# Will this change to a Trainium2 kernel pass its check?

The kernel runs 3 model parts in a row (gte, moonl, ernie) on the 8 cores of one Trainium2 chip. It is written with Tile and Bass and kept as a source tree under src/, which a build step joins into one file. The check builds it, runs it in the instruction-level simulator with the race detector on, and compares the outputs with a reference. The source before the change passes.

## The change

~~~diff
--- a/src/ernie/attn.py
+++ b/src/ernie/attn.py
@@ -7,6 +7,7 @@
     return k.bank.f32(b, COLS * n).rearrange("p (t c) -> p t c", c=COLS)
 def pe(k):
     pe, e, s = k.nc.tensor, k.e, k.s
+    landed(k, pe, "vc")
     pe.wait_ge(s.er, 3)
     pe.wait_ge(s.kev_d, 9)
     pe.wait_ge(s.kev_a, 8)
@@ -25,7 +26,6 @@
     for part, (_, _, n) in enumerate(PARTS):
         pe.matmul(bank(k, part), k.c.ones[:COLS, :], spread(e.dg[:], 1, n), start=False, stop=True, skip_group_check=True).then_inc(s.emp, 1)
     pe.matmul(new, k.c.ones[:COLS, :], e.dg[:], start=False, stop=True, skip_group_check=True).then_inc(s.emp, 1)
-    landed(k, pe, "vc")
     pe.wait_ge(s.ew, 2)
     for t in range(NK):
         last = pe.matmul(k.bank.f32(0, COLS), k.c.ones[:], e.pT[:, t, :], start=t == 0, stop=t == NK - 1)
~~~

## Review

The diff moves landed(k, pe, "vc") in src/ernie/attn.py from before the ew wait to the top of pe. This read of the file is to show what the tensor engine runs between the two places, and which other engines wait on it there.

~~~text
$ cat -n src/ernie/attn.py | sed -n '1,80p'
1	from src.common.isa import ACT, ALU, AX, spread
2	from src.common.stream import landed
3	from src.ernie.config import COLS, NK, SCALE, SEQ, SPLIT
4	PARTS = ((3, 0, SPLIT), (4, SPLIT, NK - SPLIT))
5	def bank(k, part):
6	    b, _, n = PARTS[part]
7	    return k.bank.f32(b, COLS * n).rearrange("p (t c) -> p t c", c=COLS)
8	def pe(k):
9	    pe, e, s = k.nc.tensor, k.e, k.s
10	    pe.wait_ge(s.er, 3)
11	    pe.wait_ge(s.kev_d, 9)
12	    pe.wait_ge(s.kev_a, 8)
13	    new = k.bank.f32(5, COLS)
14	    for j in range(SEQ):
15	        q = e.eq6[:, 0:8, j]
16	        pe.matmul(new[:, 8 * j : 8 * j + 8], e.eq6[:, 8, j : j + 1].to_broadcast([128, 128]), q, start=j == 0, stop=j == SEQ - 1)
17	    for part, (_, first, n) in enumerate(PARTS):
18	        for t in range(n):
19	            for j in range(SEQ):
20	                last = pe.matmul(bank(k, part)[:, t, 8 * j : 8 * j + 8], e.kT[:, 11 * j + first + t, :], e.eq6[:, 0:8, j], start=t == 0 and j == 0, stop=t == n - 1 and j == SEQ - 1)
21	        last.then_inc(s.es, 1)
22	    pe.wait_ge(s.em, 4)
23	    pe.transpose(k.bank.f32(6, 128, rows=(0, COLS)), e.m1[:], k.c.id_f[:]).then_inc(s.emp, 1)
24	    pe.wait_ge(s.em, 6)
25	    for part, (_, _, n) in enumerate(PARTS):
26	        pe.matmul(bank(k, part), k.c.ones[:COLS, :], spread(e.dg[:], 1, n), start=False, stop=True, skip_group_check=True).then_inc(s.emp, 1)
27	    pe.matmul(new, k.c.ones[:COLS, :], e.dg[:], start=False, stop=True, skip_group_check=True).then_inc(s.emp, 1)
28	    landed(k, pe, "vc")
29	    pe.wait_ge(s.ew, 2)
30	    for t in range(NK):
31	        last = pe.matmul(k.bank.f32(0, COLS), k.c.ones[:], e.pT[:, t, :], start=t == 0, stop=t == NK - 1)
32	    last.then_inc(s.ev, 1)
33	    for j in range(SEQ):
34	        for t in range(NK):
35	            last = pe.matmul(k.bank.f32(1, COLS)[:, 8 * j : 8 * j + 8], e.vc[:, j, t, :], e.pT[:, t, 8 * j : 8 * j + 8], start=t == 0, stop=t == NK - 1)
36	    last.then_inc(s.ev, 1)
37	def act(k):
38	    act, e, s = k.nc.scalar, k.e, k.s
39	    for part, (_, first, n) in enumerate(PARTS):
40	        act.wait_ge(s.emp, 2 + part)
41	        act.activation(e.pT[:, first : first + n, :], bank(k, part), ACT.Exp, scale=SCALE).then_inc(s.ew, 1)
42	    act.wait_ge(s.emp, 4)
43	    act.activation(e.pn[:], k.bank.f32(5, COLS), ACT.Exp, scale=SCALE).then_inc(s.ew, 1)
44	def dve(k):
45	    dve, e, s = k.nc.vector, k.e, k.s
46	    for part, dst in enumerate((e.m1, e.m2)):
47	        dve.wait_ge(s.es, part + 1)
48	        dve.tensor_reduce(dst[:], bank(k, part).rearrange("p t c -> p c t"), axis=AX.X, op=ALU.max).then_inc(s.em, 1)
49	    dve.wait_ge(s.em, 1)
50	    dve.tensor_tensor(e.m1[:], e.m1[:], k.bank.f32(5, COLS), op=ALU.max).then_inc(s.em, 1)
51	    dve.wait_ge(s.em, 3)
52	    dve.tensor_tensor(e.m1[:], e.m1[:], e.m2[:], op=ALU.max).then_inc(s.em, 1)
53	    dve.wait_ge(s.emp, 1)
54	    dve.tensor_reduce(e.m3[:], k.bank.f32(6, 128, rows=(0, COLS)), axis=AX.X, op=ALU.max).then_inc(s.em, 1)
55	    dve.wait_ge(s.em, 5)
56	    dve.tensor_scalar(e.dg[:], k.c.id[:COLS, :COLS], e.m3[:], -1.0, op0=ALU.mult, op1=ALU.mult).then_inc(s.em, 1)
57	    groups = lambda ap: ap.rearrange("p (j g) -> p j g", g=8)
58	    dve.wait_ge(s.ew, 3)
59	    dve.tensor_tensor(groups(e.pvn[:]), groups(e.pn[:]), spread(e.qk[:, 9, :], 2, 8), op=ALU.mult).then_inc(s.en, 1)
60	    dve.wait_ge(s.ev, 1)
61	    dve.tensor_tensor(e.tot[:], k.bank.f32(0, COLS), e.pn[:], op=ALU.add).then_inc(s.en, 1)
62	    dve.wait_ge(s.en, 2)
63	    dve.reciprocal(e.tot[:], e.tot[:]).then_inc(s.en, 1)
64	    dve.wait_ge(s.ev, 2)
65	    dve.tensor_tensor(e.pvn[:], k.bank.f32(1, COLS), e.pvn[:], op=ALU.add).then_inc(s.en, 1)
66	    dve.wait_ge(s.en, 4)
67	    dve.tensor_tensor(e.emix[:], e.pvn[:], e.tot[:], op=ALU.mult).then_inc(s.en, 1)
~~~

The diff calls landed with the name vc, and nothing printed so far defines it. This search over src is to show where landed is defined, where it is called, and where the name vc is used.

~~~text
$ grep -rnE 'landed|"vc"|\bvc\b' src
src/gte/turn.py:2:from src.common.stream import landed
src/gte/turn.py:20:        landed(k, pe, f"x{ORDER[n]}")
src/gte/turn.py:43:    landed(k, pe, "xo")
src/gte/turn.py:82:    landed(k, nc.gpsimd, "cos")
src/gte/turn.py:84:    landed(k, nc.gpsimd, "sin")
src/gte/mlp.py:4:from src.common.stream import landed
src/gte/mlp.py:12:        landed(k, pe, name)
src/gte/qkv.py:3:from src.common.stream import landed
src/gte/qkv.py:32:    landed(k, pe, "wv")
src/gte/qkv.py:33:    landed(k, pe, "bv")
src/gte/qkv.py:80:    landed(k, pool, name)
src/gte/oproj.py:4:from src.common.stream import landed
src/gte/oproj.py:11:    landed(k, pe, "gwo")
src/ernie/mlp.py:4:from src.common.stream import landed
src/ernie/mlp.py:9:        landed(k, pe, name)
src/ernie/attn.py:2:from src.common.stream import landed
src/ernie/attn.py:28:    landed(k, pe, "vc")
src/ernie/attn.py:35:            last = pe.matmul(k.bank.f32(1, COLS)[:, 8 * j : 8 * j + 8], e.vc[:, j, t, :], e.pT[:, t, 8 * j : 8 * j + 8], start=t == 0, stop=t == NK - 1)
src/ernie/plan.py:7:CACHE = stack(W3, W3 + 34 * KB, ("kT", (P, 66, 128), BF), ("vc", (P, 6, 11, 128), BF))
src/ernie/loads.py:11:    return cache(k, "vc", k.e.vc, "ernie_v_past")
src/ernie/qkv.py:5:from src.common.stream import landed
src/ernie/qkv.py:20:        landed(k, pe, name)
src/ernie/oproj.py:6:from src.common.stream import landed
src/ernie/oproj.py:11:    landed(k, pe, "ewo")
src/ernie/keys.py:1:from src.common.stream import landed
src/ernie/keys.py:7:    landed(k, pe, "kc")
src/moonl/proj.py:6:from src.common.stream import landed
src/moonl/proj.py:9:    landed(k, pe, "mwkv")
src/moonl/mlp.py:4:from src.common.stream import landed
src/moonl/mlp.py:9:        landed(k, pe, name)
src/moonl/reorder.py:1:from src.common.stream import landed
src/moonl/reorder.py:4:    landed(k, pool, "mwq")
src/moonl/lift.py:2:from src.common.stream import landed
src/moonl/lift.py:9:    landed(k, pe, "mlift")
src/moonl/inp.py:5:from src.common.stream import landed
src/moonl/inp.py:33:    landed(k, pool, "mtab")
src/moonl/oproj.py:6:from src.common.stream import landed
src/moonl/oproj.py:12:    landed(k, pe, "mwo")
src/common/stream.py:23:def landed(k, engine, name):
~~~

The read showed that wait vc now precedes the score matmuls on which dve's em and act's ew increments depend; the search put landed at src/common/stream.py:23. This read is to show which semaphore and count landed waits for, and whether loads themselves wait for earlier engine work.

~~~text
$ cat -n src/common/stream.py | sed -n '1,60p'
1	from src.common.sems import RING
2	WINDOW = 6
3	def load(name, dst, src):
4	    return (name, dst, src)
5	def gate(sem, count):
6	    return (None, sem, count)
7	def places(items):
8	    at = {}
9	    for i, (name, _, _) in enumerate(x for x in items if x[0]):
10	        at.setdefault(name, []).append(i)
11	    return at
12	def issue(k, items, i=0, window=WINDOW):
13	    sp, ring = k.nc.sync, k.s.ring
14	    for name, a, b in items:
15	        if name is None:
16	            sp.wait_ge(a, b)
17	            continue
18	        for j in (i - RING, i - window):
19	            if j >= 0 and (j == i - window or window < RING):
20	                sp.wait_ge(ring[j % RING], 16 * (j // RING + 1))
21	        sp.dma_start(a, b).then_inc(ring[i % RING], 16)
22	        i += 1
23	def landed(k, engine, name):
24	    for i in k.at[name][-RING:]:
25	        engine.wait_ge(k.s.ring[i % RING], 16 * (i // RING + 1))
26	def pieces(name, dst, src, tiles):
27	    n = dst.shape[1]
28	    return [load(name, dst[:, t : min(t + tiles, n)], src[:, t : min(t + tiles, n)]) for t in range(0, n, tiles)]
29	def by_row(k, name):
30	    return k.ins[name][:, :].rearrange("(t p) n -> p t n", p=128)
~~~

The search put the vc load at src/ernie/loads.py:11, through a function cache with tile k.e.vc. This read is to show which loads exist in that file.

~~~text
$ cat -n src/ernie/loads.py | sed -n '1,60p'
1	from concourse import bass
2	from src.common.stream import by_row, load, pieces
3	def cache(k, name, dst, source):
4	    half = k.pid % 2
5	    src = k.ins[source][:, :, :, :].rearrange("(i c x) h (p t) d -> c x h i p t d", c=4, x=2, p=128)[bass.ds(k.pid // 2, 1)].squeeze(0)
6	    return [load(name, dst[:, 3 * j + i], src[bass.ds(core, 1), bass.ds(half, 1), i].squeeze(0).squeeze(0))
7	            for j, core in enumerate((half, 1 - half)) for i in range(3)]
8	def keys(k):
9	    return cache(k, "kc", k.e.kc, "ernie_k_past")
10	def values(k):
11	    return cache(k, "vc", k.e.vc, "ernie_v_past")
12	def small(k):
13	    e = k.e
14	    return pieces("ewk", e.ewk[:], by_row(k, "ernie_w_k"), 8) + pieces("ewv", e.ewv[:], by_row(k, "ernie_w_v"), 8) + pieces("ewd", e.ewd[:], by_row(k, "ernie_w_down"), 3)
15	def queries(k):
16	    return pieces("ewq", k.e.ewq[:], by_row(k, "ernie_w_q"), 2)
17	def out_w(k):
18	    return pieces("ewo", k.e.ewo[:], by_row(k, "ernie_w_o"), 2)
19	def gate_w(k):
20	    return pieces("ewg", k.e.ewg[:], by_row(k, "ernie_w_gate"), 4)
21	def up_w(k):
22	    return pieces("ewu", k.e.ewu[:], by_row(k, "ernie_w_up"), 4)
~~~

The earlier search showed the name vc at its load, its plan and its use, not the order of the loads. This search over src is to show where attn.pe and the load functions are scheduled against each other.

~~~text
$ grep -rnE 'attn|loads|stream\.|order\(|schedule' src
src/main.py:1:from src import schedule
src/main.py:6:    schedule.run(tc, ins, outs)
src/gte/turn.py:4:from src.gte.loads import ORDER
src/schedule.py:5:from src.ernie import attn as e_attn
src/schedule.py:7:from src.ernie import loads as e_loads
src/schedule.py:12:from src.gte import attn as g_attn
src/schedule.py:13:from src.gte import loads as g_loads
src/schedule.py:20:from src.moonl import attn as m_attn
src/schedule.py:23:from src.moonl import loads as m_loads
src/schedule.py:30:def loads(k):
src/schedule.py:31:    s, gate = k.s, stream.gate
src/schedule.py:32:    values = e_loads.values(k)
src/schedule.py:33:    items = g_loads.own(k) + g_loads.up_w(k) + g_loads.down_w(k) + m_loads.queries(k)
src/schedule.py:34:    items += [gate(s.s_mix, 2 * SENT)] + m_loads.latent(k)
src/schedule.py:35:    items += [gate(s.s_x1, 3 * SENT)] + m_loads.out_w(k) + m_loads.gate_up_w(k)
src/schedule.py:36:    items += [gate(s.s_part, 3 * SENT), gate(s.dn, 4)] + e_loads.keys(k)
src/schedule.py:37:    items += [gate(s.s_lat, 4 * SENT)] + m_loads.down_w(k) + e_loads.small(k) + e_loads.gate_w(k)
src/schedule.py:39:    items += [gate(s.s_h2, 3 * SENT)] + e_loads.queries(k)
src/schedule.py:40:    items += [gate(s.kev_a, 8), gate(s.kev_d, 9)] + e_loads.out_w(k)
src/schedule.py:41:    items += [gate(s.s_mpart, 3 * SENT), gate(s.s_y, SENT)] + e_loads.up_w(k)
src/schedule.py:45:    first = g_loads.inputs(k) + g_loads.out_w(k) + g_loads.gate_w(k)
src/schedule.py:46:    stream.issue(k, first, window=sems.RING)
src/schedule.py:48:    rest = loads(k)
src/schedule.py:49:    k.at = stream.places(first + rest)
src/schedule.py:50:    stream.issue(k, rest, len(first))
src/schedule.py:63:    consts.pool_loads(k)
src/schedule.py:65:    g_attn.pool(k)
src/schedule.py:75:    m_attn.pool(k)
src/schedule.py:95:    g_attn.pe(k, k.ga)
src/schedule.py:105:    m_attn.pe(k, k.ma)
src/schedule.py:110:    e_attn.pe(k)
src/schedule.py:115:    consts.act_loads(k)
src/schedule.py:132:    e_attn.act(k)
src/schedule.py:155:    e_attn.dve(k)
src/schedule.py:164:    k.ga, k.ma = g_attn.describe(k), m_attn.describe(k)
src/common/consts.py:27:def act_loads(k):
src/common/consts.py:36:def pool_loads(k):
~~~

The results showed that vc comes from e_loads.values and that src/schedule.py:30-50 puts gates into the same sync queue, but lines 38 and 42-44 were not printed. This read is to show behind which gates vc sits.

~~~text
$ cat -n src/schedule.py | sed -n '28,106p'
28	from src.moonl import reorder as m_reorder
29	from src.moonl import rows as m_rows
30	def loads(k):
31	    s, gate = k.s, stream.gate
32	    values = e_loads.values(k)
33	    items = g_loads.own(k) + g_loads.up_w(k) + g_loads.down_w(k) + m_loads.queries(k)
34	    items += [gate(s.s_mix, 2 * SENT)] + m_loads.latent(k)
35	    items += [gate(s.s_x1, 3 * SENT)] + m_loads.out_w(k) + m_loads.gate_up_w(k)
36	    items += [gate(s.s_part, 3 * SENT), gate(s.dn, 4)] + e_loads.keys(k)
37	    items += [gate(s.s_lat, 4 * SENT)] + m_loads.down_w(k) + e_loads.small(k) + e_loads.gate_w(k)
38	    items += [gate(s.s_mmix, SENT)] + values
39	    items += [gate(s.s_h2, 3 * SENT)] + e_loads.queries(k)
40	    items += [gate(s.kev_a, 8), gate(s.kev_d, 9)] + e_loads.out_w(k)
41	    items += [gate(s.s_mpart, 3 * SENT), gate(s.s_y, SENT)] + e_loads.up_w(k)
42	    return items
43	def sp(k):
44	    nc, s = k.nc, k.s
45	    first = g_loads.inputs(k) + g_loads.out_w(k) + g_loads.gate_w(k)
46	    stream.issue(k, first, window=sems.RING)
47	    k.pid = nc.sync.partition_id()
48	    rest = loads(k)
49	    k.at = stream.places(first + rest)
50	    stream.issue(k, rest, len(first))
51	    for arrived, n, done in ((s.l0, 2, s.done0), (s.l1, 4, s.done1)):
52	        nc.sync.wait_ge(s.rw, n)
53	        nc.sync.wait_ge(arrived, FIRST_GOT)
54	        nc.sync.nop().then_inc(done, 1)
55	def pool(k):
56	    nc, s = k.nc, k.s
57	    consts.pool(k)
58	    g_qkv.pool_fill(k)
59	    g_qkv.pool(k, k.g.wkh, k.g.wk, "wk")
60	    g_turn.pool(k)
61	    g_qkv.pool(k, k.g.wqh, k.g.wq, "wq")
62	    exchange.hello(k)
63	    consts.pool_loads(k)
64	    attention.pool(k, k.ga)
65	    g_attn.pool(k)
66	    g_oproj.pool(k)
67	    m_reorder.pool(k)
68	    g_mlp.pool(k)
69	    m_inp.pool(k)
70	    m_proj.pool(k)
71	    m_lift.pool(k)
72	    g_rows.pool(k)
73	    attention.pool(k, k.ma)
74	    e_mlp.clear(k)
75	    m_attn.pool(k)
76	    m_oproj.pool(k)
77	    m_mlp.pool(k)
78	    m_rows.pool(k)
79	    e_oproj.pool(k)
80	    e_mlp.pool(k)
81	    for sem, sends in ((s.s_mpart, 3), (s.s_y, 1), (s.sent, 7)):
82	        nc.gpsimd.wait_ge(sem, sends * SENT)
83	def pe(k):
84	    k.pid_pe = k.nc.tensor.partition_id()
85	    k.nc.tensor.wait_ge(k.s.ones, 1)
86	    warm.keep(k, 6, 7)
87	    g_turn.pe(k, (0, 1, 2))
88	    g_turn.pe_biases(k)
89	    g_qkv.pe(k, 0)
90	    g_turn.pe(k, (3, 4))
91	    g_turn.pe_tables(k)
92	    g_qkv.pe(k, 1)
93	    g_qkv.pe(k, 2)
94	    g_qkv.pe_values(k)
95	    g_attn.pe(k, k.ga)
96	    g_turn.pe_own(k)
97	    params.pe(k)
98	    g_oproj.pe(k)
99	    g_mlp.pe(k)
100	    m_inp.pe(k)
101	    m_proj.pe(k)
102	    g_rows.pe(k)
103	    e_keys.pe(k)
104	    m_lift.pe(k)
105	    m_attn.pe(k, k.ma)
106	    m_oproj.pe(k)
~~~

The landed function waits on ring[i % RING] with counts from the load's position, but RING's value was not shown. This search is to show RING and every place in src that touches the ring semaphores or k.at.

~~~text
$ grep -rnE 'RING|\bring\b|k\.at\b|SENT =|kev_a|kev_d|s_y\b' src
src/ernie/attn.py:11:    pe.wait_ge(s.kev_d, 9)
src/ernie/attn.py:12:    pe.wait_ge(s.kev_a, 8)
src/ernie/keys.py:13:            pe.wait_ge(s.kev_a if g % 2 else s.kev_d, g // 2 - 1)
src/ernie/keys.py:23:    take(k, k.nc.scalar, k.nc.scalar.copy, k.s.kev_a, 1)
src/ernie/keys.py:25:    take(k, k.nc.vector, k.nc.vector.tensor_copy, k.s.kev_d, 0)
src/moonl/mlp.py:39:    exchange.to_partner(k, k.e.x6[:, 1], k.e.x6[:, 0], k.s.xy, k.s.s_y)
src/schedule.py:40:    items += [gate(s.kev_a, 8), gate(s.kev_d, 9)] + e_loads.out_w(k)
src/schedule.py:41:    items += [gate(s.s_mpart, 3 * SENT), gate(s.s_y, SENT)] + e_loads.up_w(k)
src/schedule.py:46:    stream.issue(k, first, window=sems.RING)
src/schedule.py:49:    k.at = stream.places(first + rest)
src/schedule.py:81:    for sem, sends in ((s.s_mpart, 3), (s.s_y, 1), (s.sent, 7)):
src/common/stream.py:1:from src.common.sems import RING
src/common/stream.py:13:    sp, ring = k.nc.sync, k.s.ring
src/common/stream.py:18:        for j in (i - RING, i - window):
src/common/stream.py:19:            if j >= 0 and (j == i - window or window < RING):
src/common/stream.py:20:                sp.wait_ge(ring[j % RING], 16 * (j // RING + 1))
src/common/stream.py:21:        sp.dma_start(a, b).then_inc(ring[i % RING], 16)
src/common/stream.py:24:    for i in k.at[name][-RING:]:
src/common/stream.py:25:        engine.wait_ge(k.s.ring[i % RING], 16 * (i // RING + 1))
src/common/exchange.py:3:SENT = 16
src/common/sems.py:2:RING = 12
src/common/sems.py:10:    "kp", "kev_a", "kev_d", "eq", "er", "erp", "es", "em", "emp", "ew", "ev", "en", "eo", "er2", "er3", "ex", "eg", "eh", "ed", "ef", "ey",
src/common/sems.py:13:    "s_mix", "s_x1", "s_part", "s_lat", "s_mmix", "s_h2", "s_mpart", "s_y",
src/common/sems.py:18:    s.ring = [tc.alloc_semaphore(f"ring{i}") for i in range(RING)]
~~~

The lines showed vc behind gate s_mmix at schedule.py:38 and ahead of queries behind s_h2 at line 39, and RING is 12. Which stages run between m_oproj.pe at line 106 and e_attn.pe at line 110, and what does act run before e_attn.act?

~~~text
$ cat -n src/schedule.py | sed -n '106,175p'
106	    m_oproj.pe(k)
107	    m_mlp.pe(k)
108	    m_rows.pe(k)
109	    e_qkv.pe(k)
110	    e_attn.pe(k)
111	    e_oproj.pe(k)
112	    e_mlp.pe(k)
113	    e_mlp.finish_pe(k)
114	def act(k):
115	    consts.act_loads(k)
116	    k.nc.scalar.preload_act_table_set("natural_log_exp_and_others")
117	    g_turn.act(k)
118	    g_qkv.act(k)
119	    attention.act(k, k.ga)
120	    g_turn.act_own(k)
121	    g_oproj.act(k)
122	    g_mlp.act(k)
123	    m_inp.act(k)
124	    m_proj.act(k)
125	    e_keys.act(k)
126	    m_lift.act(k)
127	    attention.act(k, k.ma)
128	    m_oproj.act(k)
129	    m_mlp.act(k)
130	    m_rows.act(k)
131	    e_qkv.act(k)
132	    e_attn.act(k)
133	    e_oproj.act(k)
134	    e_mlp.act(k)
135	    e_mlp.finish_act(k)
136	def dve(k):
137	    k.pid_dve = k.nc.vector.partition_id()
138	    g_turn.dve(k)
139	    g_qkv.dve(k)
140	    attention.dve(k, k.ga)
141	    params.dve(k)
142	    g_oproj.dve(k)
143	    g_mlp.dve(k)
144	    m_inp.dve(k)
145	    m_proj.dve(k)
146	    g_rows.dve(k)
147	    e_keys.dve(k)
148	    m_lift.dve(k)
149	    attention.dve(k, k.ma)
150	    m_oproj.dve(k)
151	    m_mlp.dve(k)
152	    m_rows.dve(k)
153	    e_qkv.dve(k)
154	    m_rows.dve_land(k)
155	    e_attn.dve(k)
156	    e_oproj.dve(k)
157	    e_mlp.dve(k)
158	    e_mlp.finish_dve(k)
159	def run(tc, ins, outs):
160	    nc = tc.nc
161	    k = SimpleNamespace(tc=tc, nc=nc, ins=ins, outs=outs, s=sems.make(tc), bank=arena.Banks(nc), tables=consts.tables(nc))
162	    k.c, k.g, k.m, k.e = (arena.place(nc, p) for p in (consts.PLAN, g_plan.PLAN, m_plan.PLAN, e_plan.PLAN))
163	    s = k.s
164	    k.ga, k.ma = g_attn.describe(k), m_attn.describe(k)
165	    placed = [t[:] for part in (k.c, k.g, k.m, k.e) for t in vars(part).values()] + [k.bank.all[:]]
166	    rows = {s.done0: k.g.land0[:], s.done1: k.m.land1[:]}
167	    done = {(sem, 1): [t] for sem, t in rows.items()} | {(s.done2, 2): [t for t in placed if all(t.tensor.name != r.tensor.name for r in rows.values())]}
168	    with tc.tile_critical(name="layers", done=done):
169	        for program in (sp, pool, pe, act, dve):
170	            program(k)
171	    out = outs[0][:, :].rearrange("(j r) d -> j r d", r=8)
172	    with tc.If(k.pid == 0):
173	        nc.sync.dma_start(out[16:80], k.g.land0[0:64])
174	        nc.sync.dma_start(out[0:16], k.g.land0[64:80])
175	        nc.sync.dma_start(outs[1][:, :].rearrange("(i r) d -> i r d", r=8), k.m.land1[:])
~~~

The earlier search showed landed at src/ernie/qkv.py:20 on the tensor engine. Loads named ewq stand behind vc in the sync queue. This read is to ask whether the tensor engine already waits for ewq there before attention, and who increments er.

~~~text
$ cat -n src/ernie/qkv.py | sed -n '1,60p'
1	from src.common.consts import col
2	from src.common.exchange import GOT
3	from src.common.isa import ACT, ALU, cast, spread
4	from src.common.norms import act_rstd
5	from src.common.stream import landed
6	def act(k):
7	    act, e, s = k.nc.scalar, k.e, k.s
8	    act.wait_ge(s.y3, 1)
9	    act.wait_ge(s.xy, GOT)
10	    act.activation(e.esq[:], e.x6[:], ACT.Square).then_inc(s.nq, 1)
11	    act.wait_ge(s.ns, 7)
12	    act_rstd(k, k.bank.f32(0, 6), 1024, k.c.eps[:, 1:2], 4, e.ers[:])
13	def pe(k):
14	    pe, e, s = k.nc.tensor, k.e, k.s
15	    pe.wait_ge(s.nq, 5)
16	    for t in range(8):
17	        last = pe.matmul(k.bank.f32(0, 6).rearrange("p (s n) -> p s n", s=2), k.c.ones[:], e.esq[:, :, t, :], start=t == 0, stop=t == 7)
18	    last.then_inc(s.ns, 1)
19	    for name in ("ewk", "ewv", "ewq"):
20	        landed(k, pe, name)
21	    pe.wait_ge(s.no, 6)
22	    ps = k.bank.f32(1, 60).rearrange("p (j s n) -> p j s n", j=10, s=2)
23	    for j in range(10):
24	        w, first = ((e.ewq, 128 * j), (e.ewk, 0), (e.ewv, 0))[max(0, j - 7)]
25	        for t in range(8):
26	            last = pe.matmul(ps[:, j], w[:, t, first : first + 128], e.eh6[:, :, t, :], start=t == 0, stop=t == 7)
27	    last.then_inc(s.eq, 1)
28	    pe.wait_ge(s.er, 1)
29	    pe.matmul(k.bank.f32(2, 54), k.c.swap_f[:], e.qk[:, 0:9].rearrange("p j n -> p (j n)"), start=True, stop=True).then_inc(s.erp, 1)
30	def dve(k):
31	    dve, e, s = k.nc.vector, k.e, k.s
32	    dve.wait_ge(s.y3, 1)
33	    dve.wait_ge(s.xy, GOT)
34	    dve.tensor_tensor(e.exg[:], e.x6[:], spread(cast(col(k, "ernie_g_a"), 3), 1, 2), op=ALU.mult).then_inc(s.ng, 1)
35	    dve.wait_ge(s.ng, 5)
36	    dve.wait_ge(s.nr, 5)
37	    dve.tensor_tensor(e.eh6[:], e.exg[:], spread(e.ers[:].rearrange("p (s n) -> p s n", s=2), 2, 8), op=ALU.mult).then_inc(s.no, 1)
38	    dve.wait_ge(s.eq, 1)
39	    dve.tensor_copy(e.qk[:].rearrange("p j n -> p (j n)"), k.bank.f32(1, 60)).then_inc(s.er, 1)
40	    dve.wait_ge(s.er, 1)
41	    dve.tensor_scalar(e.et[:], e.qk[:, 0:9], k.c.ecs[:, 0:1], None, op0=ALU.mult).then_inc(s.er, 1)
42	    dve.wait_ge(s.er, 2)
43	    dve.wait_ge(s.erp, 1)
44	    dve.scalar_tensor_tensor(e.eq6[:].rearrange("p j n -> p (j n)"), k.bank.f32(2, 54), k.c.ecs[:, 1:2], e.et[:].rearrange("p j n -> p (j n)"), op0=ALU.mult, op1=ALU.add).then_inc(s.er, 1)
~~~

The search for landed also listed src/gte/turn.py:20, a tensor-engine wait on the same ring, run from schedule.py:87 and 90. This read is to show how matmuls there depend on other engines.

~~~text
$ cat -n src/gte/turn.py | sed -n '1,60p'
1	from src.common.isa import ALU, spread
2	from src.common.stream import landed
3	from src.common import warm
4	from src.gte.loads import ORDER
5	WARM = (2, 2, 1, 0, 0)
6	def place(engine_copy, dst, src, tile):
7	    for part in range(2):
8	        col = (128 * tile - 128 + 64 * part) % 640
9	        out = dst[:, :, col : col + 64].rearrange("p t (r j) -> p t r j", r=8)
10	        last = engine_copy(out, src[:, :, 64 * part : 64 * part + 64].rearrange("p t (j r) -> p t r j", r=8))
11	    return last
12	def x_bank(k, n):
13	    return k.bank.all[:, 1024 * (n % 2) : 1024 * (n % 2) + 1024].rearrange("p (b n) -> p b n", b=2)[:, :, 0:384].rearrange("p b (t n) -> p b t n", t=3)
14	def table_bank(k, j):
15	    return k.bank.bf(2 + j, 640)
16	def pe(k, tiles):
17	    pe, g, s = k.nc.tensor, k.g, k.s
18	    pe.wait_ge(s.boot, 17)
19	    for n in tiles:
20	        landed(k, pe, f"x{ORDER[n]}")
21	        if n >= 2:
22	            pe.wait_ge(s.xt_a if n % 2 else s.xt_d, n // 2)
23	        for t in range(6):
24	            last = pe.matmul(x_bank(k, n)[:, t // 3, t % 3, :], g.x[:, ORDER[n], t::6], k.c.id[:], start=True, stop=True)
25	        last.then_inc(s.xp, 1)
26	        warm.keep(k, WARM[n], 5)
27	def pe_biases(k):
28	    pe, s = k.nc.tensor, k.s
29	    pe.wait_ge(s.par_in, 64)
30	    for part in range(2):
31	        last = pe.transpose(k.bank.bf(4, 2, at=2 * part), k.c.b_rows[:, 128 * part : 128 * part + 128], k.c.id[:2, :2])
32	    last.then_inc(s.csp, 1)
33	def pe_tables(k):
34	    pe, g, s = k.nc.tensor, k.g, k.s
35	    pe.wait_ge(s.xt_a, 2)
36	    pe.wait_ge(s.cs4, 3)
37	    for j in range(2):
38	        for tile in range(5):
39	            last = pe.transpose(table_bank(k, j)[:, 128 * tile : 128 * tile + 128], g.cs4[:, tile, j, :], k.c.id[:])
40	        last.then_inc(s.csp, 1)
41	def pe_own(k):
42	    pe, g, s = k.nc.tensor, k.g, k.s
43	    landed(k, pe, "xo")
44	    pe.wait_ge(s.dg, 8)
45	    for t in range(6):
46	        last = pe.transpose(k.bank.bf(1, 480)[:, 80 * t : 80 * t + 80], g.xo[:, t * 128 : t * 128 + 128], k.c.id[:80, :80])
47	    last.then_inc(s.own, 1)
48	def evacuate(k, engine_copy, engine, n, sem):
49	    engine.wait_ge(k.s.xp, n + 1)
50	    for b in range(2):
51	        last = place(engine_copy, k.g.xT[:, 3 * b : 3 * b + 3], x_bank(k, n)[:, b], ORDER[n])
52	    last.then_inc(sem, 1)
53	def table(k, engine_copy, engine, j, dst):
54	    engine.wait_ge(k.s.csp, j + 2)
55	    for tile in range(5):
56	        last = place(engine_copy, dst[:].unsqueeze(1), table_bank(k, j)[:, 128 * tile : 128 * tile + 128].unsqueeze(1), tile)
57	    last.then_inc(k.s.tab, 1)
58	def dve(k):
59	    nc, c, s = k.nc, k.c, k.s
60	    nc.vector.wait_ge(s.boot, 16)
~~~

Gate s_mmix stands before vc and gates s_mix, s_x1, s_part, dn, s_lat before it, all in schedule.py:34-38. This search is to show which stage sends or increments each, and whether any of them is fed by Ernie attention's es, em, emp or ew.

~~~text
$ grep -rnE 's\.(s_mmix|s_mix|s_x1|s_part|s_lat|s_h2|dn|es|emp|em|ew|ev)\b' src
src/gte/mlp.py:37:    dve.wait_ge(s.dn, 4)
src/gte/mlp.py:44:        exchange.to_die(k, [(x, g.psum[:, x - 1], g.part[:, x - 1], arrived)], s.s_part)
src/gte/attn.py:47:        exchange.to_all(k, k.g.recv[24 * part : 24 + 16 * part], k.g.mix[64 * part : 64 * part + 64, 0:x], k.s.xa, k.s.s_mix, "rearrange",
src/gte/oproj.py:54:    exchange.to_die(k, [(x, g.x1T[:, x], g.x1T[:, 0], s.xx1) for x in range(1, 4)], s.s_x1)
src/ernie/attn.py:21:        last.then_inc(s.es, 1)
src/ernie/attn.py:22:    pe.wait_ge(s.em, 4)
src/ernie/attn.py:23:    pe.transpose(k.bank.f32(6, 128, rows=(0, COLS)), e.m1[:], k.c.id_f[:]).then_inc(s.emp, 1)
src/ernie/attn.py:24:    pe.wait_ge(s.em, 6)
src/ernie/attn.py:26:        pe.matmul(bank(k, part), k.c.ones[:COLS, :], spread(e.dg[:], 1, n), start=False, stop=True, skip_group_check=True).then_inc(s.emp, 1)
src/ernie/attn.py:27:    pe.matmul(new, k.c.ones[:COLS, :], e.dg[:], start=False, stop=True, skip_group_check=True).then_inc(s.emp, 1)
src/ernie/attn.py:29:    pe.wait_ge(s.ew, 2)
src/ernie/attn.py:32:    last.then_inc(s.ev, 1)
src/ernie/attn.py:36:    last.then_inc(s.ev, 1)
src/ernie/attn.py:40:        act.wait_ge(s.emp, 2 + part)
src/ernie/attn.py:41:        act.activation(e.pT[:, first : first + n, :], bank(k, part), ACT.Exp, scale=SCALE).then_inc(s.ew, 1)
src/ernie/attn.py:42:    act.wait_ge(s.emp, 4)
src/ernie/attn.py:43:    act.activation(e.pn[:], k.bank.f32(5, COLS), ACT.Exp, scale=SCALE).then_inc(s.ew, 1)
src/ernie/attn.py:47:        dve.wait_ge(s.es, part + 1)
src/ernie/attn.py:48:        dve.tensor_reduce(dst[:], bank(k, part).rearrange("p t c -> p c t"), axis=AX.X, op=ALU.max).then_inc(s.em, 1)
src/ernie/attn.py:49:    dve.wait_ge(s.em, 1)
src/ernie/attn.py:50:    dve.tensor_tensor(e.m1[:], e.m1[:], k.bank.f32(5, COLS), op=ALU.max).then_inc(s.em, 1)
src/ernie/attn.py:51:    dve.wait_ge(s.em, 3)
src/ernie/attn.py:52:    dve.tensor_tensor(e.m1[:], e.m1[:], e.m2[:], op=ALU.max).then_inc(s.em, 1)
src/ernie/attn.py:53:    dve.wait_ge(s.emp, 1)
src/ernie/attn.py:54:    dve.tensor_reduce(e.m3[:], k.bank.f32(6, 128, rows=(0, COLS)), axis=AX.X, op=ALU.max).then_inc(s.em, 1)
src/ernie/attn.py:55:    dve.wait_ge(s.em, 5)
src/ernie/attn.py:56:    dve.tensor_scalar(e.dg[:], k.c.id[:COLS, :COLS], e.m3[:], -1.0, op0=ALU.mult, op1=ALU.mult).then_inc(s.em, 1)
src/ernie/attn.py:58:    dve.wait_ge(s.ew, 3)
src/ernie/attn.py:60:    dve.wait_ge(s.ev, 1)
src/ernie/attn.py:64:    dve.wait_ge(s.ev, 2)
src/moonl/proj.py:67:    for sem, sends in ((s.s_mix, 2), (s.s_x1, 3), (s.s_part, 3)):
src/moonl/proj.py:70:    exchange.to_all(k, m.krA[64:96], m.krT[64:96, :], s.xk, s.s_lat, "repeat", "R p f -> S p R f")
src/moonl/proj.py:72:    exchange.to_all(k, m.latA[:].rearrange("p r t n -> p r (t n)"), m.latT[:].rearrange("p t n -> p (t n)"), s.xl, s.s_lat, "repeat", "R p f -> S p R f")
src/moonl/proj.py:74:    exchange.to_all(k, m.qA[0:64], m.qn[:], s.xn, s.s_lat, "rearrange", "R (h d) S n -> S d R (h n)", h=2)
src/moonl/proj.py:76:    exchange.to_all(k, m.qA[64:96], m.qr[:].rearrange("p x h n -> p x (h n)"), s.xr, s.s_lat, "rearrange", "R (S d) x c -> S (x d) R c", d=16)
src/moonl/mlp.py:29:    dve.wait_ge(s.dn, 8)
src/moonl/attn.py:46:    k.nc.gpsimd.wait_ge(k.s.s_lat, 4 * SENT)
src/moonl/attn.py:48:    exchange.to_all(k, m.mixR[:], m.mix[:], k.s.xm, k.s.s_mmix, "rearrange", "R (S i) b n -> S (b i) R n", i=16)
src/moonl/oproj.py:45:    exchange.to_die(k, [(x, k.m.h2[:, x], k.m.h2[:, 0], k.s.xx2) for x in range(1, 4)], k.s.s_h2)
src/schedule.py:34:    items += [gate(s.s_mix, 2 * SENT)] + m_loads.latent(k)
(47 lines in all)
~~~

The lines showed ewq, queued after vc, already awaited at src/ernie/qkv.py:19-20 before schedule.py:110, and s_mmix sent from src/moonl/attn.py:48, not from Ernie attention. The ring count would still fail if cleared or lowered. This search asks whether src contains any clear, decrement or set of a semaphore.

~~~text
$ grep -rnE 'sem_clear|clear\(|then_dec|then_set|sem_set|wait_eq|wait_le|reset' src
src/ernie/mlp.py:37:def clear(k):
src/schedule.py:74:    e_mlp.clear(k)
~~~

The last search showed one definition named clear, at src/ernie/mlp.py:37, called at src/schedule.py:74; its body was not read, so what it clears stays open and likely concerns a tile. No then_dec, wait_eq or wait_le matched in src.

## Verdict

1. The change moves landed(k, pe, "vc") from src/ernie/attn.py:28 to the top of pe. It removes no wait; the score matmuls, the transpose and the emp increments now also wait for the V cache.
2. Lost wait: the reader of e.vc in that file is line 35, still behind the moved wait in the tensor engine's order. pT keeps its wait on ew 2 at line 29. The loads and placements are unchanged.
3. Cycle: dve and act need es and emp from pe (attn.py:40-53), so vc must not need them. The sync queue puts vc behind gate s_mmix (schedule.py:38), which src/moonl/attn.py:48 sends; the pool queue runs it at schedule.py:75, after e_mlp.clear (line 74) and before e_oproj.pool and e_mlp.pool (lines 79-80). Queries stand behind vc in the same queue (line 39), and src/ernie/qkv.py:19-20 makes the tensor engine wait for ewq before e_attn.pe (schedule.py:109-110). So vc was already issued by then, and only its own transfers remain. The gates kev_a, kev_d, s_mpart and s_y stand after vc (lines 40-41).
4. Ring counts: landed waits for 16 * (i // 12 + 1) on ring[i % 12]; before it issues load i, stream.py:18-21 waits for load i-12, the last on the same ring semaphore, and at window 6 for load i-6 as well. The waits are ge, so an earlier or later position is met by the same increments. The body of clear in src/ernie/mlp.py:37 is unread and open, weighed as small since the change does not touch it.
5. The weightiest risk, the cycle, does not close. The cost is likely time.

Forecast: passes.

## The check

~~~text
tile_stack_gte_moonl_ernie.py: 43 modules, 1729 lines
Relative error of output 0 in the simulator: 3.685e-03
Relative error of output 1 in the simulator: 6.470e-03
Relative error of output 2 in the simulator: 8.131e-03
1 passed
~~~

## What the pass rests on

The check passed, and its lines do not tell which wait carries it; the body of clear also stays unread. The moved wait itself orders the vc loads before attn.py:35, but ewq's wait may imply part of it. How many tiles has ewq in the plan, and so how many loads?

~~~text
$ grep -rnE '"ewq"|"vc"|^W3|^KB|"pT"' src/ernie
src/ernie/attn.py:10:    landed(k, pe, "vc")
src/ernie/plan.py:7:CACHE = stack(W3, W3 + 34 * KB, ("kT", (P, 66, 128), BF), ("vc", (P, 6, 11, 128), BF))
src/ernie/plan.py:8:PROJ = stack(W3 + 34 * KB, END, ("ewq", (P, 8, 1024), BF))
src/ernie/plan.py:16:    ("m1", (P, 48), F32), ("m2", (P, 48), F32), ("m3", (48, 1), F32), ("dg", (48, 48), BF), ("pT", (P, 11, 48), BF), ("pn", (P, 48), F32), ("pvn", (P, 48), F32), ("tot", (P, 48), F32),
src/ernie/loads.py:11:    return cache(k, "vc", k.e.vc, "ernie_v_past")
src/ernie/loads.py:16:    return pieces("ewq", k.e.ewq[:], by_row(k, "ernie_w_q"), 2)
src/ernie/qkv.py:19:    for name in ("ewk", "ewv", "ewq"):
~~~

The earlier lines did not show how the race detector orders DMA transfers of one queue. If transfers of the sync queue counted as ordered by issue, a wait for ewq could cover vc. Where in docs does the detector name RaceCondition?

~~~text
$ grep -rnE 'RaceCondition|race_detect|happens.before|vector.clock' docs
(library or docs, not printed)
~~~

ewq has 8 tiles in pieces of 2, so 4 loads directly behind the 6 vc loads; the docs search pointed to a page on DMA and to Tile's clock, and did not show how the detector orders transfers of one queue. Does the kernel still pass once the tensor engine's own wait for vc is gone?

The moved wait at src/ernie/attn.py:10 guards the read of e.vc at line 35 against the six vc loads. Without it the tensor engine waits for the four ewq loads; by stream.py:18-20 each was issued after the load six places earlier, which covers the first four vc loads. The last two, the slices e.vc[:, 4] and e.vc[:, 5], then have no completion wait before the matmuls that read them, so the kernel should fail as a data race, likely without a wrong value in time.

~~~diff
--- a/src/ernie/attn.py
+++ b/src/ernie/attn.py
@@ -7,7 +7,6 @@
     return k.bank.f32(b, COLS * n).rearrange("p (t c) -> p t c", c=COLS)
 def pe(k):
     pe, e, s = k.nc.tensor, k.e, k.s
-    landed(k, pe, "vc")
     pe.wait_ge(s.er, 3)
     pe.wait_ge(s.kev_d, 9)
     pe.wait_ge(s.kev_a, 8)
~~~

Likely a data race: RaceCondition between a DMA write of e.vc, at slice 4 or 5, issued at src/common/stream.py:21 and the tensor engine's read in the matmul of src/ernie/attn.py:35 (line 34 after the edit).

~~~text
tile_stack_gte_moonl_ernie.py: 43 modules, 1728 lines
Relative error of output 0 in the simulator: 3.685e-03
Relative error of output 1 in the simulator: 6.470e-03
Relative error of output 2 in the simulator: 8.131e-03
1 passed
~~~

The kernel still passes without that wait, so the claim that vc slices 4 and 5 were left unordered was wrong; completions of later sync-queue loads, such as ewq's, likely cover them. What stays is the cycle: does the moved wait block if vc's issue depends on Ernie's score matmuls?

The change rests on the sync queue issuing vc without needing anything that pe in src/ernie/attn.py does after the moved wait. The patch takes that order away: vc goes behind the ewq loads and behind a gate on es 2, which the score matmuls raise (lines 17-21 of attn.py as listed before the change). With the wait at its old place after those matmuls this would likely run; with the wait at line 10 the tensor engine should wait for a vc ring, sync for es, and the vector and scalar engines behind them.

~~~diff
--- a/src/schedule.py
+++ b/src/schedule.py
@@ -35,8 +35,8 @@
     items += [gate(s.s_x1, 3 * SENT)] + m_loads.out_w(k) + m_loads.gate_up_w(k)
     items += [gate(s.s_part, 3 * SENT), gate(s.dn, 4)] + e_loads.keys(k)
     items += [gate(s.s_lat, 4 * SENT)] + m_loads.down_w(k) + e_loads.small(k) + e_loads.gate_w(k)
-    items += [gate(s.s_mmix, SENT)] + values
-    items += [gate(s.s_h2, 3 * SENT)] + e_loads.queries(k)
+    items += [gate(s.s_mmix, SENT)]
+    items += [gate(s.s_h2, 3 * SENT)] + e_loads.queries(k) + [gate(s.es, 2)] + values
     items += [gate(s.kev_a, 8), gate(s.kev_d, 9)] + e_loads.out_w(k)
     items += [gate(s.s_mpart, 3 * SENT), gate(s.s_y, SENT)] + e_loads.up_w(k)
     return items
~~~

Likely a deadlock of the run, naming semaphores: the tensor engine should wait for a ring semaphore from stream.py:25, called at attn.py:10, and the sync engine for es to reach 2 at stream.py:16.

~~~text
tile_stack_gte_moonl_ernie.py: 43 modules, 1729 lines
E   concourse.bass_interp.DeadlockException: Deadlock detected!
Core 0 deadlocked waiting for Sem174 (es), sem=0 is_ge 2 in I-447
Core 0 deadlocked waiting for Sem183 (ex), sem=0 is_ge 1 in I-4360
Core 0 deadlocked waiting for Sem176 (emp), sem=0 is_ge 2 in I-7565
Core 0 deadlocked waiting for Sem234 (ring8), sem=80 is_ge 96 in I-6993
Core 0 deadlocked waiting for Sem174 (es), sem=0 is_ge 1 in I-7872
(cores stuck: [0, 1, 2, 3, 4, 5, 6, 7]; every core's waits and its program are in check.log)
1 failed
~~~

## Why

The change passes because the issue of vc needs nothing that pe in src/ernie/attn.py does after the moved wait: in src/schedule.py:38-39 vc stands in the sync queue ahead of ewq, for which e_qkv.pe waits before e_attn.pe. The second try put vc behind a gate on es 2; that run deadlocked, with waits on es, emp and ring8 listed. The old place of the wait was not run with that gate.

The first try slipped in taking vc slices 4 and 5, without a direct wait, for unordered: without landed(k, pe, "vc") the kernel passed, and the runs do not isolate what orders them.

In these runs, attention held with vc issued without a gate on es, and deadlocked with vc gated on the es that pe raises only after waiting for vc.

Read before the verdict: src/ernie/attn.py:1-80, src/common/stream.py:1-60, src/ernie/loads.py:1-60, src/schedule.py:28-106, src/schedule.py:106-175, src/ernie/qkv.py:1-60, src/gte/turn.py:1-60.
